# Will this change to a Trainium2 kernel pass its check?

The kernel runs 3 model parts in a row (switch, bloom560, glmedge) on the 8 cores of one Trainium2 chip. It is written with Tile and Bass and kept as a source tree under src/, which a build step joins into one file. The check builds it, runs it in the instruction-level simulator with the race detector on, and compares the outputs with a reference. The source before the change passes.

## The change

~~~diff
--- a/src/bloom560/attention.py
+++ b/src/bloom560/attention.py
@@ -1,6 +1,7 @@
 from src.bloom560.qkv import K, Q, TURNED, V, Projection
 from src.common.arena import BF
 from src.common.kernel import ACTF, ALU
+from src.common.warm import warm
 PHASES = ((0, 0), (1, 0), (0, 1), (1, 1))
 SLOTS = 4
 ALL = (slice(0, 128), slice(2, 130))
@@ -130,12 +131,13 @@
     one.project(K)
     one.project(Q)
     one.project(V)
-    beside(phases[0], None, steps={3: one.turn})
+    idle = lambda bank: (lambda: warm(k, bank, 1))
+    beside(phases[0], None, steps={0: idle(7), 1: idle(7), 2: idle(7), 3: one.turn})
     def keys():
         two.project(K, one.ticks[K])
         k.pe.wait(k.nc.sync, k.pe.n)
         loads()
-    beside(phases[1], phases[0], tail=(keys, lambda: two.project(Q, one.ticks[V])))
+    beside(phases[1], phases[0], steps={i: idle(7) for i in range(4)}, tail=(keys, lambda: two.project(Q, one.ticks[V])))
     free = lambda: [(k.act, t["sent", 0])]
     beside(phases[2], phases[1], steps={1: lambda: two.project(V, free()), 2: two.turn})
     beside(phases[3], phases[2])
--- a/src/bloom560/sections.py
+++ b/src/bloom560/sections.py
@@ -11,12 +11,12 @@
         k, "bloom_norm",
         pe="ps comb back_in ident z2 vrows wraw2 ba2 wext2 bx2 zeros",
         act="ps y0b mv2 z2t",
-        dve="ps y0b st2 mv2 z2 cols bias2 qa2 qb2 ka2 kb2 v2",
+        dve="y0b st2 mv2 z2 cols bias2 qa2 qb2 ka2 kb2 v2",
     ):
         prepare.biases(k)
         warm(k, 6, 6)
         front.norm(k, *combine.combine(k))
-        finished(k, k.dve, "z2t")
+        finished(k, k.dve, "z2t", "ps")
         prepare.pad(k)
 def attend(k):
     with section(
@@ -39,7 +39,7 @@
         k, "bloom_mlp",
         pe="ps zeros ones brow2 ident y0b got2 wo2 z3 h3t hid2 y1b odd3h " + " ".join(f"wu2_{i} wd2_{i}" for i in range(8)),
         act="ps mv2 shift2 z3 h3t gm2f bm2f hid2 cols y1b r3",
-        dve="ps st2 mv2 shift2 z3 h3t gm2f bm2f y1b junk3 r3 odd3 odd3r odd3h strip3 own3 g3 g3f w3g w3u",
+        dve="st2 mv2 shift2 z3 h3t gm2f bm2f y1b junk3 r3 odd3 odd3r odd3h strip3 own3 g3 g3f w3u",
     ):
         late = load.load_down(k, (6, 7))
         gain = glm_load.load_gain(k)
@@ -57,6 +57,6 @@
         glm_mlp.fold(k, loaded, "up", range(4))
         done = mlp.down(k, gelu, late)
         glm_front.turn(k, *glm_front.round_rows(k, done))
-        finished(k, k.dve, "x4own")
+        finished(k, k.dve, "x4own", "ps", "w3g")
         glm_mlp.fold(k, loaded, "up", range(4, 8))
 
~~~

## Review

The diff adds warm calls on bank 7 as steps of the first two phases in src/bloom560/attention.py, and moves ps in src/bloom560/sections.py. What do the lines around the first hunk show about beside, its steps, and the banks that the phases use?

~~~text
$ cat -n src/bloom560/attention.py | sed -n '1,80p'
1	from src.bloom560.qkv import K, Q, TURNED, V, Projection
2	from src.common.arena import BF
3	from src.common.kernel import ACTF, ALU
4	PHASES = ((0, 0), (1, 0), (0, 1), (1, 1))
5	SLOTS = 4
6	ALL = (slice(0, 128), slice(2, 130))
7	OWN = (slice(0, 64), slice(63, 127))
8	SUM = (64, 127)
9	class Phase:
10	    def __init__(self, k, x, t, projections):
11	        self.k, self.x, self.t, self.projections = k, x, t, projections
12	        self.h, self.c = PHASES[x]
13	        self.q, self.key = (k.a.qb2, k.a.kb2) if self.h else (k.a.qa2, k.a.ka2)
14	        self.tiles, self.keys = range(4 * self.c, 4 * self.c + 4), range(4 * self.c + 4)
15	    def wait_for(self, *what):
16	        for projection in self.projections[: self.c + 1]:
17	            for m in what:
18	                for counter, tick in projection.ticks[m]:
19	                    counter.wait(self.k.nc.tensor, tick)
20	    def slot(self):
21	        s = self.t["s1"]
22	        self.t["s1"] += 1
23	        if ("read", s - 2) in self.t:
24	            counter, tick = self.t["read", s - 2]
25	            counter.wait(self.k.nc.tensor, tick)
26	        return s, self.k.a.bank(2 * (s % 2), 2)
27	    def score(self, i):
28	        k, a, nc = self.k, self.k.a, self.k.nc
29	        if i == self.tiles[0]:
30	            self.wait_for(Q, K)
31	        n, (s, out) = 128 * i + 128, self.slot()
32	        for x in range(0, n, 512):
33	            last = nc.tensor.matmul(out[:, x : min(n, x + 512)], self.q[:, 128 * i : 128 * i + 128], self.key[:, x : min(n, x + 512)], start=True, stop=True)
34	        k.pe.wait(nc.vector, k.pe(last))
35	        self.t["read", s] = k.dve, k.dve(nc.vector.tensor_tensor_reduce(
36	            out=out[:, 0:n], in0=out[:, 0:n], in1=a.alibi2[:, self.h, 1024 - n : 1024], scale=-1.0, scalar=3.0e38,
37	            op0=ALU.add, op1=ALU.min, accum_out=a.negm2[:, self.h, i : i + 1],
38	        ))
39	    def terms(self):
40	        a, v, h, dve = self.k.a, self.k.nc.vector, self.h, self.k.dve
41	        own = slice(self.tiles[0], self.tiles[-1] + 1)
42	        dve.wait(v, dve.n)
43	        dve.wait(v, dve(v.tensor_tensor(a.negm2[:, h, own], a.negm2[:, h, own], a.slr2[:, h, own], op=ALU.subtract)))
44	        dve.wait(v, dve(v.tensor_copy(a.cc2[:, h, own, 0], a.negm2[:, h, own])))
45	        self.t["terms", self.x] = dve(v.tensor_tensor(a.cc2[:, h, own, 1], a.negm2[:, h, own], a.cc2[:, h, own, 0], op=ALU.subtract))
46	    def rows(self):
47	        k, a, nc = self.k, self.k.a, self.k.nc
48	        k.dve.wait(nc.tensor, self.t["terms", self.x])
49	        s, out = self.slot()
50	        for i in self.tiles:
51	            last = nc.tensor.matmul(out[0:2, 128 * (i % 4) : 128 * (i % 4) + 128], a.cc2[:, self.h, i, :], a.ident[:], start=True, stop=True)
52	        k.pe.wait(nc.scalar, k.pe(last))
53	        at = 0 if self.h else 64
54	        tick = k.act(nc.scalar.copy(self.q[at : at + 2, 512 * self.c : 512 * self.c + 512], out[0:2, 0:512]))
55	        self.t["read", s] = k.act, tick
56	        self.t["rows", self.x] = tick
57	    def weigh(self, j):
58	        k, a, nc, t, c = self.k, self.k.a, self.k.nc, self.t, self.c
59	        s = t["s2"]
60	        t["s2"] += 1
61	        lo = max(128 * j, 512 * c)
62	        n = 512 * c + 512 - lo
63	        if j == 0:
64	            self.wait_for(TURNED)
65	            k.act.wait(nc.tensor, t["rows", self.x])
66	        if s >= 2:
67	            k.act.wait(nc.tensor, t["exp", s - 2])
68	        out, diagonal = a.bank(4 + s % 2)[:, 0:n], 128 * j >= 512 * c
69	        last = nc.tensor.matmul(out, self.key[:, 128 * j : 128 * j + 128], self.q[:, lo : lo + n], start=True, stop=not diagonal)
70	        if diagonal:
71	            last = nc.tensor.matmul(out[:, 0:128], a.ident[:], a.future[:], start=False, stop=True)
72	        k.pe.wait(nc.scalar, k.pe(last))
73	        if s >= SLOTS:
74	            k.pe.wait(nc.scalar, t["mix", s - SLOTS])
75	        t["exp", s] = k.act(nc.scalar.activation(a.pt2[:, s % SLOTS, 0:n], out, ACTF.Exp, bias=a.slr2[:, self.h, j : j + 1]))
76	        self.t[self.x, j] = s
77	    def mix(self, j):
78	        k, a, nc, t, c = self.k, self.k.a, self.k.nc, self.t, self.c
79	        s, first = t[self.x, j], max(j, 4 * c)
80	        if j == 0 and self.x >= 2:
~~~

Lines 1-80 show score slots in banks 0-3 and weigh in banks 4 and 5; the use of bank 7 is not shown yet. What do the following lines of mix, beside and the hunk show about bank 7, and when does each warm step run relative to them?

~~~text
$ cat -n src/bloom560/attention.py | sed -n '77,145p'
77	    def mix(self, j):
78	        k, a, nc, t, c = self.k, self.k.a, self.k.nc, self.t, self.c
79	        s, first = t[self.x, j], max(j, 4 * c)
80	        if j == 0 and self.x >= 2:
81	            k.act.wait(nc.tensor, t["sent", self.x - 2])
82	        k.act.wait(nc.tensor, t["exp", s])
83	        for i in range(first, 4 * c + 4):
84	            out = a.bank(6 + self.x % 2)[:, 128 * (i - 4 * c) : 128 * (i - 4 * c) + 128]
85	            p = a.pt2[:, s % SLOTS, 128 * (i - first) : 128 * (i - first) + 128]
86	            last = nc.tensor.matmul(out, p, a.v2[:, j, ALL[self.h]], start=j == 0 and i == first, stop=i == j, skip_group_check=True)
87	        t["mix", s] = t["mixed", self.x] = k.pe(last)
88	    def finish(self):
89	        k, a, nc, v, dve, bank = self.k, self.k.a, self.k.nc, self.k.nc.vector, self.k.dve, 6 + self.x % 2
90	        out = a.bank(bank).rearrange("p (u e) -> p u e", u=4)
91	        k.pe.wait(v, self.t["mixed", self.x])
92	        dve.wait(v, dve(v.reciprocal(a.rec2[:, 0:4], out[:, :, SUM[self.h]])))
93	        dve.wait(nc.tensor, dve(v.tensor_tensor(a.nat2[:], out[:, :, OWN[self.h]], a.rec2[:, 0:4].unsqueeze(2).broadcast_to([128, 4, 64]), op=ALU.mult)))
94	        turned = a.bank(bank, dtype=BF)[0:64, 0:512]
95	        for u in range(4):
96	            last = nc.tensor.transpose(turned[:, 128 * u : 128 * u + 128], a.nat2[:, u, :], a.ident[:])
97	        k.pe.wait(nc.scalar, k.pe(last))
98	        mix = a.mix2[64 * self.h : 64 * self.h + 64, :, 64 * self.c : 64 * self.c + 64].rearrange("p s (b j) -> p b s j", b=2)
99	        self.t["sent", self.x] = k.act(nc.scalar.copy(mix, turned.rearrange("p (b s j) -> p b s j", b=2, s=8)))
100	def beside(one, two, steps={}, tail=()):
101	    todo = [] if two is None else list(two.keys)
102	    behind = None
103	    for i in range(4):
104	        if one is not None:
105	            one.score(one.tiles[i])
106	        for _ in range(-(-len(todo) // (4 - i))):
107	            j = todo.pop(0)
108	            two.weigh(j)
109	            if behind is not None:
110	                two.mix(behind)
111	            behind = j
112	        if i in steps:
113	            steps[i]()
114	    if one is not None:
115	        one.terms()
116	    if tail:
117	        tail[0]()
118	    if two is not None:
119	        two.mix(behind)
120	    if one is not None:
121	        one.rows()
122	    if tail:
123	        tail[1]()
124	    if two is not None:
125	        two.finish()
126	def attention(k, loads):
127	    t = {"s1": 0, "s2": 0}
128	    one, two = Projection(k, 0, (0, 1, 3, 5)), Projection(k, 1, (3, 1, 6, 6))
129	    phases = [Phase(k, x, t, (one, two)) for x in range(4)]
130	    one.project(K)
131	    one.project(Q)
132	    one.project(V)
133	    beside(phases[0], None, steps={3: one.turn})
134	    def keys():
135	        two.project(K, one.ticks[K])
136	        k.pe.wait(k.nc.sync, k.pe.n)
137	        loads()
138	    beside(phases[1], phases[0], tail=(keys, lambda: two.project(Q, one.ticks[V])))
139	    free = lambda: [(k.act, t["sent", 0])]
140	    beside(phases[2], phases[1], steps={1: lambda: two.project(V, free()), 2: two.turn})
141	    beside(phases[3], phases[2])
142	    beside(None, phases[3])
~~~

Lines 77-99 place phase x in bank 6 + x % 2, and lines 138-140 have phase 0 (bank 6) mixed during the second set of warm steps, and phase 1 (bank 7) only afterwards. Where is warm defined, and who else calls it or names bank 7?

~~~text
$ grep -rnE 'warm|bank\(|finished|def bank' src
src/bloom560/sections.py:3:from src.common.order import finished, section
src/bloom560/sections.py:4:from src.common.warm import warm
src/bloom560/sections.py:17:        warm(k, 6, 6)
src/bloom560/sections.py:19:        finished(k, k.dve, "z2t")
src/bloom560/sections.py:34:        warm(k, 3, 16)
src/bloom560/sections.py:46:        warm(k, 2, 12)
src/bloom560/sections.py:60:        finished(k, k.dve, "x4own")
src/bloom560/mlp.py:9:        bank = a.bank(3 + g % 4)
src/bloom560/front.py:17:        zt = a.bank(2 + i, dtype=BF)[:, 0:384]
src/bloom560/outproj.py:37:        zt = a.bank(bank, dtype=BF)
src/bloom560/attention.py:26:        return s, self.k.a.bank(2 * (s % 2), 2)
src/bloom560/attention.py:68:        out, diagonal = a.bank(4 + s % 2)[:, 0:n], 128 * j >= 512 * c
src/bloom560/attention.py:84:            out = a.bank(6 + self.x % 2)[:, 128 * (i - 4 * c) : 128 * (i - 4 * c) + 128]
src/bloom560/attention.py:90:        out = a.bank(bank).rearrange("p (u e) -> p u e", u=4)
src/bloom560/attention.py:94:        turned = a.bank(bank, dtype=BF)[0:64, 0:512]
src/bloom560/prepare.py:50:    pe.wait(v, pe(columns.turn(k, a.bank(7))))
src/bloom560/prepare.py:51:    cols = dve(v.tensor_copy(a.cols[:], a.bank(7).bitcast(BF)[:, 0 : columns.NT]))
src/bloom560/prepare.py:54:        out = a.bank(7)[:, m : m + 1]
src/bloom560/prepare.py:62:    dve.wait(v, dve(v.tensor_tensor(a.bias2[:, 0:3], a.bank(7)[:, 0:3], a.cols[:, at : at + 3], op=ALU.add)))
src/bloom560/qkv.py:13:        cols, bank, head_a, head_b = slice(512 * c, 512 * c + 512), a.bank(self.banks[m]), slice(0, 64), slice(64, 128)
src/bloom560/qkv.py:26:        vt = a.bank(self.banks[TURNED], dtype=BF)[:, 0:512]
src/switch/experts.py:8:        outs = {t: a.bank(bank)[:, 256 * (t % 2) : 256 * (t % 2) + SLOTS] for t in tiles}
src/switch/experts.py:25:        out, cols = a.bank((5, 6, 4, 7)[m % 4]), slice(128 * m, 128 * m + 128)
src/switch/experts.py:42:        first, second = a.bank(low)[:, 0 : hi - lo], a.bank(high)[:, 0 : hi - lo]
src/switch/experts.py:61:            out = a.bank(banks[h])[:, (hi - lo) * h * (lo > 0) : (hi - lo) * (h * (lo > 0) + 1)]
src/switch/experts.py:69:            k.act(nc.scalar.copy(a.back[:, :, lo:hi], a.bank(3).rearrange("p (h f) -> p h f", h=2)))
src/switch/sections.py:6:from src.common.warm import warm
src/switch/sections.py:80:        warm(k, 6, 12)
src/switch/sections.py:92:        warm(k, 5, 12)
src/switch/route.py:18:    nc, a, ps = k.nc, k.a, k.a.bank(6)
src/switch/route.py:25:    a, v, dve, ps = k.a, k.nc.vector, k.dve, k.a.bank(6)
src/switch/route.py:36:    k.pe.wait(v, k.pe(nc.tensor.matmul(a.bank(6)[:, 17:18], a.blocks[:], a.nrowb[:, 0:1], start=True, stop=True)))
src/switch/route.py:37:    return k.dve(v.tensor_copy(a.nrow[:, 1:2], a.bank(6)[:, 17:18]))
src/switch/route.py:58:    bank = a.bank(7, dtype=BF)
src/switch/front.py:15:    turned = a.bank(4 + i % 4, dtype=BF)[:, 0:D]
src/switch/front.py:42:            last = nc.tensor.matmul(a.bank(half)[:, 128 * i : 128 * i + 128], row, a.ident[:], start=term is a.r1h, stop=term is a.r1l)
src/switch/front.py:44:    return act(s.copy(a.rb1[:, 512 * half : 512 * half + 512], a.bank(half))), r1
src/switch/outproj.py:39:        last = nc.tensor.matmul(a.bank(6)[:, 2 * h : 2 * h + 2], a.sel[:, h, :], a.rhl[:], start=True, stop=True)
src/switch/outproj.py:41:    dve.wait(v, dve(v.tensor_copy(a.rr[:, 2:6], a.bank(6)[:, 0:4])))
src/switch/attention.py:13:        q, out = (a.qb1 if head else a.qa1)[:, 128 * tile : 128 * tile + 128], a.bank(2 * (n % 2), 2)
(67 lines in all)
~~~

Line 128 of src/bloom560/attention.py gives each Projection a tuple of four numbers, likely banks, and the import names src/bloom560/qkv.py. Which bank does turn use, which banks do the projections use, and what do they wait for?

~~~text
$ cat -n src/bloom560/qkv.py | sed -n '1,70p'
1	from src.bloom560.config import KIN
2	from src.common.arena import BF
3	from src.common.kernel import ACTF, ALU, chain
4	Q, K, V, TURNED = range(4)
5	class Projection:
6	    def __init__(self, k, c, banks):
7	        self.k, self.c, self.banks, self.ticks = k, c, banks, {}
8	    def project(self, m, free=()):
9	        k, a, c, nc, v, s = self.k, self.k.a, self.c, self.k.nc, self.k.nc.vector, self.k.nc.scalar
10	        z = (a.zall2_1 if c else a.zall2_0)[:].rearrange("p r k (b j) -> p k b r j", b=2)
11	        for counter, tick in free:
12	            counter.wait(nc.tensor, tick)
13	        cols, bank, head_a, head_b = slice(512 * c, 512 * c + 512), a.bank(self.banks[m]), slice(0, 64), slice(64, 128)
14	        k.pe.wait(s, k.pe(chain(nc, bank.rearrange("p (b r j) -> p b r j", b=2, r=8), ((a.wqkv2[:, i, m, :], z[:, i, :, :, :]) for i in range(KIN)))))
15	        if m == V:
16	            self.ticks[V] = [(k.act, k.act(s.activation(a.vt2[:, cols], bank, ACTF.Identity, bias=a.bias2[:, 2:3])))]
17	            return
18	        k.pe.wait(v, k.pe.n)
19	        tile_a, tile_b, scale, bias_a = (a.ka2, a.kb2, 1.0, a.bias2[:, 1:2]) if m == K else (a.qa2, a.qb2, 0.125, a.bias2[:, 3:4])
20	        one = k.act(s.activation(tile_a[head_a, cols], bank[head_a, :], ACTF.Identity, bias=bias_a[head_a, :], scale=scale))
21	        two = k.dve(v.tensor_scalar(tile_b[head_b, cols], bank[head_b, :], a.bias2[head_b, m : m + 1], scale, op0=ALU.add, op1=ALU.mult))
22	        self.ticks[m] = [(k.act, one), (k.dve, two)]
23	    def turn(self):
24	        k, a, c, nc = self.k, self.k.a, self.c, self.k.nc
25	        k.act.wait(nc.tensor, self.ticks[V][0][1])
26	        vt = a.bank(self.banks[TURNED], dtype=BF)[:, 0:512]
27	        for i in range(4):
28	            last = nc.tensor.transpose(vt[:, 128 * i : 128 * i + 128], a.vt2[:, 512 * c + 128 * i : 512 * c + 128 * i + 128], a.ident[:])
29	        k.pe.wait(nc.scalar, k.pe(last))
30	        out = a.v2[:, 4 * c : 4 * c + 4, :].rearrange("p i (h e) -> p i h e", h=2)[:, :, :, 0:64]
31	        self.ticks[TURNED] = [(k.act, k.act(nc.scalar.copy(out, vt.rearrange("p (i h e) -> p i h e", i=4, h=2))))]
~~~

Lines 13, 26 of src/bloom560/qkv.py with line 128 of attention.py place the projections in banks 0, 1, 3, 5 and 6, not 7. Grep also listed line 3 of sections.py as the import of finished. What does warm from src/common/warm.py do: which tiles does it read, what does it write, and does it bump a semaphore?

~~~text
$ cat -n src/common/warm.py | sed -n '1,30p'
1	def warm(k, bank, n):
2	    for _ in range(n):
3	        k.nc.tensor.matmul(k.a.bank(bank), k.a.zeros[:, 0:128], k.a.zeros[:], start=True, stop=True)
~~~

The second half of the diff moves ps and w3g from the dve string of section to finished, and line 3 of src/bloom560/sections.py imports both from src.common.order. What does section do with a name in these strings, and what does finished do with extra names?

~~~text
$ cat -n src/common/order.py | sed -n '1,70p'
1	from contextlib import contextmanager
2	class Counter:
3	    def __init__(self, tc, name, engine):
4	        self.sem, self.engine, self.n = tc.alloc_semaphore(name), engine, 0
5	        self.seen = {}
6	    def __call__(self, ins, by=1):
7	        ins.then_inc(self.sem, by)
8	        self.n += by
9	        return self.n
10	    def wait(self, engine, tick):
11	        if tick > self.seen.get(engine, 0):
12	            engine.wait_ge(self.sem, tick)
13	            self.seen[engine] = tick
14	    def reset(self):
15	        self.n, self.seen = 0, {}
16	def finished(k, counter, *names):
17	    k.early.setdefault((counter.sem, counter.n), []).extend(getattr(k.a, x)[:] for x in names)
18	@contextmanager
19	def section(k, name, **uses):
20	    counters = dict(pe=k.pe, act=k.act, dve=k.dve, pool=k.pool)
21	    for c in counters.values():
22	        c.reset()
23	    k.stream.reset()
24	    k.early, done = {}, {}
25	    with k.tc.tile_critical(name=name, done=done):
26	        yield
27	        for which, names in uses.items():
28	            c = counters[which]
29	            assert c.n, (name, which)
30	            done.setdefault((c.sem, c.n), []).extend(getattr(k.a, x)[:] for x in names.split())
31	        for key, tensors in (*k.early.items(), *k.stream.done.items()):
32	            done.setdefault(key, []).extend(tensors)
~~~

The hunks of src/bloom560/sections.py show only parts of the three sections. Which tiles does each section declare per engine, is the zeros tile among those of the attention section, and what order do the calls run in?

~~~text
$ cat -n src/bloom560/sections.py | sed -n '1,62p'
1	from src.bloom560 import attention, front, load, mlp, outproj, prepare
2	from src.common.norm import LN_EXP
3	from src.common.order import finished, section
4	from src.common.warm import warm
5	from src.glmedge import front as glm_front
6	from src.glmedge import load as glm_load
7	from src.glmedge import mlp as glm_mlp
8	from src.switch import combine
9	def begin(k):
10	    with section(
11	        k, "bloom_norm",
12	        pe="ps comb back_in ident z2 vrows wraw2 ba2 wext2 bx2 zeros",
13	        act="ps y0b mv2 z2t",
14	        dve="ps y0b st2 mv2 z2 cols bias2 qa2 qb2 ka2 kb2 v2",
15	    ):
16	        prepare.biases(k)
17	        warm(k, 6, 6)
18	        front.norm(k, *combine.combine(k))
19	        finished(k, k.dve, "z2t")
20	        prepare.pad(k)
21	def attend(k):
22	    with section(
23	        k, "bloom_attention",
24	        pe="ps ident wqkv2 zall2_0 zall2_1 vt2 qa2 qb2 ka2 kb2 cc2 future pt2 v2 nat2 zeros",
25	        act="ps bias2 qa2 ka2 qb2 vt2 v2 slr2 pt2 mix2",
26	        dve="ps bias2 qb2 kb2 alibi2 negm2 slr2 cc2 rec2 nat2",
27	        pool="strip3 odd3",
28	    ):
29	        glm_front.constants(k)
30	        def loads():
31	            load.load_up(k, (2, 7))
32	            load.load_row_biases(k)
33	            load.load_down(k, range(2, 6))
34	        warm(k, 3, 16)
35	        attention.attention(k, loads)
36	def feed(k):
37	    nc = k.nc
38	    with section(
39	        k, "bloom_mlp",
40	        pe="ps zeros ones brow2 ident y0b got2 wo2 z3 h3t hid2 y1b odd3h " + " ".join(f"wu2_{i} wd2_{i}" for i in range(8)),
41	        act="ps mv2 shift2 z3 h3t gm2f bm2f hid2 cols y1b r3",
42	        dve="ps st2 mv2 shift2 z3 h3t gm2f bm2f y1b junk3 r3 odd3 odd3r odd3h strip3 own3 g3 g3f w3g w3u",
43	    ):
44	        late = load.load_down(k, (6, 7))
45	        gain = glm_load.load_gain(k)
46	        warm(k, 2, 12)
47	        ticks = outproj.project(k)
48	        k.pe.wait(nc.sync, ticks[1])
49	        loaded = glm_load.load_gate_up(k) | {"g": gain}
50	        ready = outproj.norm(k, ticks)
51	        glm_front.own_rows(k)
52	        gelu = mlp.up(k, ready)
53	        k.pe.wait(nc.sync, k.pe.n)
54	        glm_load.load_down(k)
55	        nc.scalar.preload_act_table_set(LN_EXP)
56	        glm_mlp.fold(k, loaded, "gate", range(8))
57	        glm_mlp.fold(k, loaded, "up", range(4))
58	        done = mlp.down(k, gelu, late)
59	        glm_front.turn(k, *glm_front.round_rows(k, done))
60	        finished(k, k.dve, "x4own")
61	        glm_mlp.fold(k, loaded, "up", range(4, 8))
~~~

Hazards to settle: bank 7 shared with a warm write (the bank tuples and lines 84, 90 and 94 of attention.py bear on it); the early ps release before prepare.pad; the early ps and w3g release before the last fold. src/common/order.py line 17 records the tick at its call. Does pad in src/bloom560/prepare.py touch ps, and what counts does bank 7 have there?

~~~text
$ cat -n src/bloom560/prepare.py | sed -n '25,90p'
25	    pool.wait(v, pool(g.iota(a.counti[:, 0:8], pattern=[[128, 8]], base=0, channel_multiplier=1)))
26	    for h in range(2):
27	        v.tensor_scalar_mul(a.slr2[:, h, :], a.counti[:, 0:8], a.slope2[:, h : h + 1])
28	    yield
29	    dve.wait(g, scaled)
30	    for h in range(2):
31	        out = a.alibi2[:, h, :]
32	        last = g.affine_select(out=out, in_=out, pattern=[[-1, 1024]], compare_op=ALU.is_ge, fill=-BIG, base=896, channel_multiplier=1)
33	    pool(last)
34	    for f, b in ((a.ga2f, a.ga2), (a.gx2f, a.gx2), (a.gm2f, a.gm2)):
35	        v.tensor_copy(f[:], b[:])
36	    cast = dve(v.tensor_copy(a.bm2f[:], a.bm2[:]))
37	    dve.wait(s, cast)
38	    dve.wait(v, cast)
39	    scaled = None
40	    for t in range(KIN + 1):
41	        if scaled is not None:
42	            act.wait(v, scaled)
43	            out = a.wqkv2[0:43, t - 1, :, :]
44	            dve(v.scalar_tensor_tensor(out, a.wext2[0:43, :, t - 1, :], a.gx2f[0:43, t - 1 : t], out, op0=ALU.mult, op1=ALU.add))
45	        if t < KIN:
46	            scaled = act(s.activation(a.wqkv2[:, t, :, :], a.wraw2[:, :, t, :], ACTF.Copy, scale=a.ga2f[:, t : t + 1]))
47	        yield
48	def biases(k):
49	    nc, a, v, pe, dve = k.nc, k.a, k.nc.vector, k.pe, k.dve
50	    pe.wait(v, pe(columns.turn(k, a.bank(7))))
51	    cols = dve(v.tensor_copy(a.cols[:], a.bank(7).bitcast(BF)[:, 0 : columns.NT]))
52	    dve.wait(nc.tensor, cols)
53	    for m in range(3):
54	        out = a.bank(7)[:, m : m + 1]
55	        for t in range(KIN):
56	            nc.tensor.matmul(out, a.wraw2[:, m, t, :], a.ba2[:, t : t + 1], start=t == 0, stop=False)
57	        for t in range(KIN):
58	            last = nc.tensor.matmul(out, a.wext2[0:43, m, t, :], a.bx2[0:43, t : t + 1], start=False, stop=t == KIN - 1)
59	    pe.wait(v, pe(last))
60	    dve.wait(v, cols)
61	    at = columns.AT["bloom560_b_q"]
62	    dve.wait(v, dve(v.tensor_tensor(a.bias2[:, 0:3], a.bank(7)[:, 0:3], a.cols[:, at : at + 3], op=ALU.add)))
63	    dve(v.tensor_scalar(a.bias2[:, 3:4], a.bias2[:, 0:1], 0.125, None, op0=ALU.mult))
~~~

The last fold of src/bloom560/sections.py line 61 runs after the early tick that now releases ps and w3g. Where in src is w3g named, where is fold defined, and which line picks between gate and up?

~~~text
$ grep -rnE 'w3g|w3u|def fold|def round_rows|def turn|x4own|"gate"|"up"' src
src/bloom560/sections.py:42:        dve="ps st2 mv2 shift2 z3 h3t gm2f bm2f y1b junk3 r3 odd3 odd3r odd3h strip3 own3 g3 g3f w3g w3u",
src/bloom560/sections.py:56:        glm_mlp.fold(k, loaded, "gate", range(8))
src/bloom560/sections.py:57:        glm_mlp.fold(k, loaded, "up", range(4))
src/bloom560/sections.py:60:        finished(k, k.dve, "x4own")
src/bloom560/sections.py:61:        glm_mlp.fold(k, loaded, "up", range(4, 8))
src/bloom560/qkv.py:23:    def turn(self):
src/switch/route.py:56:def turn(k):
src/switch/front.py:10:def turn(k, got, ready, i):
src/switch/attention.py:33:    def turn(self, n):
src/switch/attention.py:65:    def turn_back(self, g):
src/switch/load.py:18:    for name, tile in (("gate", k.a.w_e_gate), ("up", k.a.w_e_up), ("down", k.a.w_e_down)):
src/switch/qkv.py:12:def fold_gain(k, got, gain, mats):
src/schedule.py:21:        exchange(k, [(a.x4[:], a.x4own[:])], repeat="R p k m -> S p R k m")
src/common/columns.py:13:def turn(k, out):
src/common/columns.py:15:def turned(a, name, i=0):
src/glmedge/sections.py:7:        pe="ps w3g w3u x4 own3 y1b hid3 wd3 zeros",
src/glmedge/mlp.py:4:def fold(k, loaded, name, tiles):
src/glmedge/mlp.py:12:    w = a.w3g if name == "gate" else a.w3u
src/glmedge/mlp.py:24:        for i, w in enumerate((a.w3g, a.w3u)):
src/glmedge/front.py:14:def round_rows(k, done):
src/glmedge/front.py:29:def turn(k, one, two, rstd):
src/glmedge/front.py:41:    dve(v.tensor_copy(a.x4own[:], out[:, 0:128].rearrange("p (k j) -> p k j", k=KT)))
src/glmedge/plan.py:3:    **stack(WO2, ("w3g", [2, 8, 768], BF), ("w3u", [2, 8, 768], BF), end=A0 + 22_016),
src/glmedge/plan.py:7:    **stack(A0 + 30_208, ("hid3", [6, 128], BF), ("gate3", [768], F32), ("y2b", [256], BF), ("junk3", [512], BF), ("x4own", [8, 16], BF), end=A0 + 38_400),
src/glmedge/load.py:6:    for name, tile in (("gate", a.w3g), ("up", a.w3u)):
~~~

The read up to line 63 of src/bloom560/prepare.py did not show pad; it showed biases reading bank 7 on vector at line 62, with no later bank there. The grep placed fold at line 4 and the choice of w3g at line 12 of src/glmedge/mlp.py. Which engine and counter does fold use, and does the up half touch w3g or a bank?

~~~text
$ cat -n src/glmedge/mlp.py | sed -n '1,40p'
1	from src.common.kernel import ACTF, ALU
2	from src.glmedge.config import FT, KT
3	BANKS = (0, 1, 2, 7)
4	def fold(k, loaded, name, tiles):
5	    a, v, dve = k.a, k.nc.vector, k.dve
6	    if "g" in loaded:
7	        for ticket in loaded.pop("g"):
8	            v.wait_ge(*ticket)
9	        dve.wait(v, dve(v.tensor_copy(a.g3f[:], a.g3[:])))
10	    for ticket in loaded.pop(name, ()):
11	        v.wait_ge(*ticket)
12	    w = a.w3g if name == "gate" else a.w3u
13	    for t in tiles:
14	        last = v.tensor_scalar_mul(w[:, 0, t, :], w[:, 0, t, :], a.g3f[:, 0, t : t + 1])
15	    dve.wait(v, dve(last))
16	    for t in tiles:
17	        last = v.scalar_tensor_tensor(w[:, 0, t, :], w[:, 1, t, :], a.g3f[:, 1, t : t + 1], w[:, 0, t, :], op0=ALU.mult, op1=ALU.add)
18	    dve(last)
19	def gate_up(k):
20	    nc, a, pe, v, s, dve, act = k.nc, k.a, k.pe, k.nc.vector, k.nc.scalar, k.dve, k.act
21	    hid = a.hid3[:].rearrange("p m t -> p (m t)")
22	    ticks = []
23	    for first, n in ((0, 4), (4, 2)):
24	        for i, w in enumerate((a.w3g, a.w3u)):
25	            for m in range(first, first + n):
26	                out = a.bank(3 + 2 * i + first // 4)[:, 128 * (m % 4) : 128 * (m % 4) + 128]
27	                for t in range(KT):
28	                    last = nc.tensor.matmul(out, w[:, 0, t, 128 * m : 128 * m + 128], a.x4[:, :, t, :], start=t == 0, stop=t == KT - 1)
29	            tick = pe(last)
30	            pe.wait(v if i else s, tick)
31	            lo, hi = 128 * first, 128 * (first + n)
32	            if i == 0:
33	                gate = act(s.activation(a.gate3[:, lo:hi], a.bank(3 + first // 4)[:, 0 : hi - lo], ACTF.Silu))
34	            else:
35	                act.wait(v, gate)
36	                ticks.append(dve(v.tensor_tensor(hid[:, lo:hi], a.gate3[:, lo:hi], a.bank(5 + first // 4)[:, 0 : hi - lo], op=ALU.mult)))
37	    return ticks
38	def down(k, hid):
39	    nc, a, pe = k.nc, k.a, k.pe
40	    for n in range(4):
~~~

Lines 4-18 of src/glmedge/mlp.py hold fold, which runs on vector with the dve counter and names no bank; pad is still unseen, since lines 25-63 of src/bloom560/prepare.py do not hold it. Does the opening of that file define pad, and does pad read or write a PSUM bank?

~~~text
$ cat -n src/bloom560/prepare.py | sed -n '1,24p'
1	from src.bloom560.config import BIG, KIN
2	from src.common import columns
3	from src.common.arena import BF
4	from src.common.kernel import ACTF, ALU
5	def zero(k):
6	    a, g = k.a, k.nc.gpsimd
7	    for tile in (a.gx2, a.bx2):
8	        g.memset(tile[:], 0.0)
9	    return k.pool(g.memset(a.wext2[:, :, 4:6, :], 0.0))
10	def pad(k):
11	    a, v = k.a, k.nc.vector
12	    for tile, rows in ((a.qa2, slice(64, 128)), (a.qb2, slice(0, 64)), (a.ka2, slice(64, 128)), (a.kb2, slice(0, 64))):
13	        tick = k.dve(v.memset(tile[rows, :], 0.0))
14	    k.dve.wait(v, tick)
15	    v.memset(a.ka2[64:66, :], 1.0)
16	    v.memset(a.kb2[0:2, :], 1.0)
17	    k.dve(v.memset(a.v2[:, :, 64::65], 1.0))
18	def alongside(k):
19	    a, g, v, s, pool, dve, act = k.a, k.nc.gpsimd, k.nc.vector, k.nc.scalar, k.pool, k.dve, k.act
20	    ints = a.alibi2[:, 1, :].bitcast(a.counti.dtype)
21	    pool.wait(v, pool(g.iota(ints, pattern=[[1, 1024]], base=-896, channel_multiplier=-1)))
22	    dve.wait(v, dve(v.tensor_scalar_mul(a.alibi2[:, 0, :], ints, a.slope2[:, 0:1])))
23	    yield
24	    scaled = dve(v.tensor_scalar_mul(a.alibi2[:, 1, :], ints, a.slope2[:, 1:2]))
~~~

Line 17 of src/glmedge/mlp.py and lines 10-17 of src/bloom560/prepare.py name no bank, and the up half takes w3u, so w3g and ps are not written after the early tick by those calls. Where is the zeros tile, which warm reads through the attention phases, placed and written, and which tiles are stacked beside it?

~~~text
$ grep -rnE 'zeros|"ps"|class Arena' src
src/bloom560/sections.py:12:        pe="ps comb back_in ident z2 vrows wraw2 ba2 wext2 bx2 zeros",
src/bloom560/sections.py:24:        pe="ps ident wqkv2 zall2_0 zall2_1 vt2 qa2 qb2 ka2 kb2 cc2 future pt2 v2 nat2 zeros",
src/bloom560/sections.py:40:        pe="ps zeros ones brow2 ident y0b got2 wo2 z3 h3t hid2 y1b odd3h " + " ".join(f"wu2_{i} wd2_{i}" for i in range(8)),
src/bloom560/load.py:3:def load_qkv(k, zeros):
src/bloom560/load.py:5:    k.pool.wait(k.nc.sync, zeros)
src/switch/experts.py:37:def down(k, hid, zeros):
src/switch/experts.py:39:    k.pool.wait(nc.tensor, zeros)
src/switch/sections.py:22:            zeros = k.pool(nc.gpsimd.memset(tile[:], 0.0))
src/switch/sections.py:52:        k.pool.wait(nc.vector, zeros)
src/switch/sections.py:69:        attention.attention(k, {"ready": ready, "zeros": zeros, "bias": got_b})
src/switch/sections.py:74:        pe="ps ident selg compact xo got1 wo1 sel h1 rhl zeros",
src/switch/sections.py:86:        pe="ps sent_in compact hc w_e_gate w_e_up hid1 w_e_down expand eo zeros",
src/switch/attention.py:84:    u.k.pool.wait(nc.vector, ticks["zeros"])
src/common/warm.py:3:        k.nc.tensor.matmul(k.a.bank(bank), k.a.zeros[:, 0:128], k.a.zeros[:], start=True, stop=True)
src/common/arena.py:14:class Arena:
src/common/arena.py:25:        self.ps = nc.alloc_psum_tensor("ps", [128, 4096], F32)
src/common/constants.py:15:    ("zeros", [512], BF),
src/common/constants.py:17:ALL = "ident flip future below blocks ones zeros count pos16 row16 counti"
src/common/constants.py:24:    for tile in (a.flip, a.future, a.below, a.blocks, a.zeros):
src/glmedge/sections.py:7:        pe="ps w3g w3u x4 own3 y1b hid3 wd3 zeros",
src/glmedge/sections.py:15:    with section(k, "glm_sum", pe="ps ident parts3 zeros", act="ps y2b"):
~~~

The grep showed zeros as a [512] constant at line 15 of src/common/constants.py, named in the attention section's pe string; its offset and neighbours were not shown. Bank 7 and the early releases come out ordered on the lines read; the library's handling of early ticks and the zeros placement stay open and are weighed as likely sound. Does the changed kernel pass the check?

## Verdict

1. The change adds 3 and 4 warm matmuls on bank 7 in the first two beside calls, and releases ps and w3g at earlier dve ticks.
2. Bank 7: score and rows use banks 0-3 (attention.py:26), weigh 4 and 5 (68), Projection 0, 1, 3, 5, 6 (128). Phase 1 is the first on bank 7 (84), mixed from line 140 on, after the warm matmuls and on the same tensor queue. Its first matmul has start=True, as phases 2 and 3 have over stale banks 6 and 7.
3. Warm issues no wait and raises no counter (warm.py:1-3); since it waits for nothing, no cycle arises. Later counted matmuls on that queue cover it for the pe release.
4. ps in bloom_norm: the bank 7 reads at prepare.py:62 precede the tick taken at sections.py:19, and pad (prepare.py:10-17) names no bank. This tick now orders the old vector reads before the next section.
5. bloom_mlp: the gate fold (sections.py:56) writes w3g before line 60; the late fold takes w3u (mlp.py:12) and names no bank. w3u keeps the final tick.
6. Open: the offset of zeros (no line seen gives it), and the bodies of front.norm, combine and most of glm_front.turn. z2t and x4own already use those same early ticks, so a failure there weighs little. The heaviest risk, an early ps release, likely holds.

Forecast: passes.

## The check

~~~text
tile_stack_switch_bloom560_glmedge.py: 38 modules, 1522 lines
Relative error of output 0 in the simulator: 4.050e-03
Relative error of output 1 in the simulator: 6.750e-03
Relative error of output 2 in the simulator: 8.001e-03
1 passed
~~~

## What the pass rests on

The check passed, with relative errors of 4.050e-03, 6.750e-03 and 8.001e-03. The buffer choice that matters is bank 7 for the warm writes of the second beside call, since lines 84 and 90 of src/bloom560/attention.py keep the sums of phase 0 in bank 6. What does the check report if those four writes go to bank 6?

Bank 7 keeps the zero matmuls of the second beside call away from bank 6, where phase 0 accumulates its mix until finish. In bank 6 the writes stand on the tensor queue before mix(0) and after each of mix(0), mix(1) and mix(2), so no order is missing, but they erase the sums of tiles 0 to 2. Only tile 3 then still receives mix(3). The reciprocal at line 92 should meet zero sums, and line 93 should multiply zero by infinity.

~~~diff
--- a/src/bloom560/attention.py
+++ b/src/bloom560/attention.py
@@ -137,7 +137,7 @@
         two.project(K, one.ticks[K])
         k.pe.wait(k.nc.sync, k.pe.n)
         loads()
-    beside(phases[1], phases[0], steps={i: idle(7) for i in range(4)}, tail=(keys, lambda: two.project(Q, one.ticks[V])))
+    beside(phases[1], phases[0], steps={i: idle(6) for i in range(4)}, tail=(keys, lambda: two.project(Q, one.ticks[V])))
     free = lambda: [(k.act, t["sent", 0])]
     beside(phases[2], phases[1], steps={1: lambda: two.project(V, free()), 2: two.turn})
     beside(phases[3], phases[2])
~~~

NaN or inf: the build passes, no race is reported, and the simulator stops on a non-finite value at the reciprocal or the multiply of phase 0 in src/bloom560/attention.py, lines 92-93 before the change.

~~~text
tile_stack_switch_bloom560_glmedge.py: 38 modules, 1522 lines
E   concourse.bass_interp.WorkerFailure: Worker process crashed during simulation: 1 (exit code 1), 4 (exit code 1), 5 (exit code 1), 6 (exit code 1), 7 (exit code 1), 8 (exit code 1)
E   Worker 1 raised bass_rust.NonfiniteError: timed_kernel/rec2_225 has 24576 nonfinite elements, 75%
E   caused by RuntimeError: in instruction I-1941: OpDebugInfo(OpDebugInfoData { op_name: None, tensorizer_id: None, filename: Some("tile_stack_switch_bloom560_glmedge.py"), lineno: Some(319), bass_funcname: Some("bloom560_attention__Phase.finish"), kernel_name: Some("test_tile_stack_switch_bloom560_glmedge:timed_kernel"), 
E   (The other workers' errors are in this exception's `raised`, and on stderr.)
1 failed
~~~

## Why

In src/bloom560/attention.py the seven added warm matmuls write zeros to bank 7, while the sums of phase 0 belong to bank 6 (line 84). Phase 1, the first to mix in bank 7, does so at line 140, after the warm steps on the same tensor queue. The changed kernel passed. With the second call's four warm matmuls sent to bank 6, worker 1 stopped in Phase.finish with 75% of rec2 nonfinite, which fits the writes after mix(0), mix(1) and mix(2) erasing the sums of three of four tiles. The runs do not isolate the earlier dve ticks for ps and w3g, nor the first call's three warm matmuls.

In these runs, phase 0 held where no zero matmul wrote its bank between its first and last mix, and failed where some did.

Read before the verdict: src/bloom560/attention.py:1-80, src/bloom560/attention.py:77-145, src/bloom560/qkv.py:1-70, src/common/warm.py:1-30, src/common/order.py:1-70, src/bloom560/sections.py:1-62, src/bloom560/prepare.py:25-90, src/glmedge/mlp.py:1-40, src/bloom560/prepare.py:1-24.
